# Will this change to a Trainium2 kernel pass its check?

The kernel runs 3 model parts in a row (olmo, olmoed, whisper) on the 8 cores of one Trainium2 chip. It is written with Tile and Bass and kept as a source tree under src/, which a build step joins into one file. The check builds it, runs it in the instruction-level simulator with the race detector on, and compares the outputs with a reference. The source before the change passes.

## The change

~~~diff
--- a/src/olmo/ffn.py
+++ b/src/olmo/ffn.py
@@ -43,15 +43,15 @@
     weight = lambda m: k.wd[m // 2][:, m % 2, 512 * n : 512 * (n + 1)]
     contract(k, ps[:], hidden, weight, ms, ms[0] == 0, ms[-1] == FT - 1)
 def down_copy(k, ps, i, n, copy):
-    last = copy(k.part[i][n][:], ps[:])
+    copy(k.part[i][n][:], ps[:])
     k.ex.send(k.part_all[i][:, 512 * n : 512 * (n + 1)], k.part[i][n][:], f"part{i}", rearrange="R (S t) f -> S (R t) f")
-    return last
 def down_by_arrival(k, i, banks, copies):
     ps = [k.bank(b, [P, 512], F32, "dn") for b in banks]
     for q in range(FT // 2):
         for n in range(4):
             down_sum(k, ps[n], i, n, range(2 * q, 2 * q + 2))
-    return [down_copy(k, ps[n], i, n, copies[n]) for n in range(4)][-1]
+    for n in range(4):
+        down_copy(k, ps[n], i, n, copies[n])
 def down_units(k, i, banks, copies):
     def half(n, h):
         k.fill.flush()
--- a/src/olmo/final.py
+++ b/src/olmo/final.py
@@ -16,5 +16,5 @@
     tot = k.bank(bank, [P, 1], F32, "ft")
     k.nc.tensor.matmul(tot[:], k.blk[:], st[:, 0:1], start=True, stop=True)
     inv_rms(k, st[:, 1:2], tot[:], EPS, 1.0 / D)
-    return k.nc.vector.scalar_tensor_tensor(out=out, in0=t, scalar=st[:, 1:2], in1=k.late[:, i, :], op0=ALU.mult, op1=ALU.add)
+    k.nc.vector.scalar_tensor_tensor(out=out, in0=t, scalar=st[:, 1:2], in1=k.late[:, i, :], op0=ALU.mult, op1=ALU.add)
 
--- a/src/olmo/plan.py
+++ b/src/olmo/plan.py
@@ -31,7 +31,7 @@
     sets=("ssq0", "ssq1", "mix0", "mix1"),
     reuse={
         "y0": "ssq0", "sums": "ssq0", "rows1": "ssq0", "y1": "ssq1", "part1": "ssq1",
-        "part0": "mix0", "parts": "mix0", "x": "mix1", "x2": "mix1",
+        "part0": "mix0", "parts": "mix0", "hidden": "mix0", "x": "mix1", "x2": "mix1",
     },
 )
 def flat(t):
--- a/src/olmo/stages.py
+++ b/src/olmo/stages.py
@@ -120,17 +120,18 @@
 def first_sums(k):
     k.tile("late", [P, 4, CW], F32, area="over", at=24)
     k.part = [[k.tile(f"part{i}_{n}", [P, 512], area="over", at=12 + 4 * i + n) for n in range(4)] for i in range(NT)]
-    sent = down_by_arrival(k, 0, (0, 1, 2, 3), copies(k, "ADAD"))
+    down_by_arrival(k, 0, (0, 1, 2, 3), copies(k, "ADAD"))
     k.ex.arrive("part0")
-    return sent
+    return k.ex.let_go(*(t[0:1, 0:1] for t in k.part[0]))
 def first_rows(k, next_x):
     gate_up(k, 1, range(6, 10))
     square_rows(k, fold_partials(k, 0, 1), 0)
     own_sums(k, 0, 0)
     own_rows(k, 0)
     gate_up(k, 1, (10,))
-    sent = norm_and_add(k, 0, 2, k.tile("rows0", [P, CW])[:])
+    norm_and_add(k, 0, 2, k.tile("rows0", [P, CW])[:])
     rows_to_all(k, k.rows0[:], next_x)
+    sent = k.ex.let_go(k.rows0[0:1, 0:1])
     gate_up(k, 1, range(11, 14))
     k.nc.scalar.preload_act_table_set("silu_and_others")
     finish_hidden(k, 1, range(14, KT))
--- a/src/olmoed/experts.py
+++ b/src/olmoed/experts.py
@@ -25,7 +25,7 @@
     sum_squares(k, k.rstd2[:], k.x2, k.tile("sq_junk2", [T, D], area="tail")[:])
     inv_rms(k, k.rstd2[:], k.rstd2[:], EPS, 1.0 / D)
     nc.scalar.preload_act_table_set("silu_and_others")
-    nc.scalar.copy(out=k.tile("x2_cols", [T, DT], area="late")[:], in_=k.x2[:, of_member(k, DT, TEAM)])
+    nc.scalar.copy(out=k.tile("x2_cols", [T, DT], area="cols")[:], in_=k.x2[:, of_member(k, DT, TEAM)])
 def gate_up_half(k, c, wait=0):
     for n, (ps, name) in enumerate(((k.ps_g, "w_gate"), (k.ps_u, "w_up"))):
         if n:
--- a/src/olmoed/loads.py
+++ b/src/olmoed/loads.py
@@ -1,7 +1,6 @@
 from src.common.rope import angle_load
 from src.common.stream import Load, as_row
 from src.olmoed.config import D, DC, DT, F, HL, KT, X, XC, XT
-DEPTH = 4
 def small_load(k):
     ins = k.ins
     k.maps("w", "wd")
--- a/src/olmoed/plan.py
+++ b/src/olmoed/plan.py
@@ -19,18 +19,16 @@
     "over_c": Span("rest", 4, 8),
     "slots": Span("rest", 22.5, 3.5),
     "out": Span("rest", 26, 4),
-    "over_b": Span("rest", 26, over=("out",)),
-    "late": Span("rest", 26, over=("out", "over_b")),
+    "over_b": Span("rest", 26, 12.75, over=("out",)),
+    "late": Span("rest", 26, 12.75, over=("out", "over_b")),
+    "cols": Span("rest", 38.75, 1),
 }
 TURN = (0, 1, 2, 3, 4)
 BANK = {"warm": 5, "sums0": 6, "sums1": 7}
 def receive(k, before):
     k.st_every = before.ssq_all[0]
     k.parts, k.x2, k.x2_tile = flat(before.y_all1), flat(before.mix_all0), before.mix_all0
+    k.hid_all = k.parts.rearrange("p (r f) -> p r f", r=TEAM)
 OVERFLOW = Phase("over_c", {"over_every": ([128, CORES, F],)}, sets=("over",))
-HIDDEN = Phase(
-    "hidden",
-    {"hid_all": ([128, TEAM, F],), "halves": ([T, CORES, DT],)},
-    sets=("hidden", "y"),
-)
+SUMS = Phase("hidden", {"halves": ([T, CORES, DT],)}, sets=("y",))
 
--- a/src/olmoed/stages.py
+++ b/src/olmoed/stages.py
@@ -6,7 +6,7 @@
 from src.olmoed.config import DC, F, T
 from src.olmoed.constants import own_tokens, spread_expert_gain, spread_gates, spread_input_gain
 from src.olmoed.experts import exchange_hidden, gate_up_half, gather_tokens, hidden, token_rms
-from src.olmoed.loads import DEPTH, down_loads
+from src.olmoed.loads import down_loads
 from src.olmoed.outproj import send_partial_rows, send_residual_rows
 from src.olmoed.qkv import input_rms, project, transpose_x
 from src.olmoed.routing import assign_slots, count_tokens, slot_scales, slots_on_partitions
@@ -52,7 +52,7 @@
     k.ps_g, k.ps_u = k.turn([128, F]), k.turn([128, F])
     k.ps_last = [k.turn([128, F // 2]) for _ in range(2)]
     gate_up_half(k, 0)
-    k.stream(down_loads(k), depth=DEPTH)
+    k.stream(down_loads(k))
     slot_scales(k)
     gate_up_half(k, 1, wait=WAIT_UP)
     hidden(k)
--- a/src/schedule.py
+++ b/src/schedule.py
@@ -21,7 +21,6 @@
     run_olmoed(olmo, olmoed, whisper)
     run_whisper(whisper)
 def run_olmo(olmo, olmoed):
-    load = lambda loads: olmoed.stream(loads, depth=olmoed_loads.DEPTH)
     with olmo.ex.phase(olmo_plan.PHASE, [*olmo_plan.PHASE.tiles(olmo), olmoed.x]):
         olmo_stages.start(olmo)
         olmo_stages.queries_and_keys(olmo)
@@ -31,25 +30,25 @@
         olmoed_constants(olmoed)
         olmoed.stream([olmoed_loads.small_load(olmoed)])
         olmo_stages.hidden(olmo)
-        olmo_stages.first_sums(olmo)
-        load(olmoed_loads.attention_loads(olmoed))
-        olmo_stages.first_rows(olmo, olmoed.x)
-        load(olmoed_loads.expert_loads(olmoed))
+        sent = olmo_stages.first_sums(olmo)
+        loads = olmoed_loads.attention_loads(olmoed)
+        olmoed.stream(loads[:5], behind=sent)
+        sent = olmo_stages.first_rows(olmo, olmoed.x)
+        olmoed.stream(loads[5:] + olmoed_loads.expert_loads(olmoed), behind=sent)
         olmoed.fill = olmo.fill
         olmoed_plan.receive(olmoed, olmo)
         olmoed_stages.prepare(olmoed)
         olmoed_stages.attention(olmoed)
         olmoed_stages.partial_rows(olmoed)
-        load(olmoed_loads.late_expert_loads(olmoed))
+        olmoed.stream(olmoed_loads.late_expert_loads(olmoed))
         olmoed_stages.finished_rows(olmoed)
         store(olmo, olmo.out[0:P, :], olmoed.x[:])
         olmo_stages.last_rows(olmo)
+        olmoed_stages.experts(olmoed)
 def run_olmoed(olmo, olmoed, whisper):
-    shared = olmoed_plan.HIDDEN.tiles(olmoed)
+    store_slots(olmo, olmo.out[P:, :], olmo.out_all)
     overflow(olmoed)
-    with olmoed.ex.phase(olmoed_plan.HIDDEN, shared):
-        olmoed_stages.experts(olmoed)
-        store_slots(olmo, olmo.out[P:, :], olmo.out_all)
+    with olmoed.ex.phase(olmoed_plan.SUMS, olmoed_plan.SUMS.tiles(olmoed)):
         masks_on_pool(whisper)
         vector_tiles(whisper)
         whisper.stream(whisper_loads.first_loads(whisper))
~~~

## Review

The diff moves experts(olmoed) into the olmo phase, before store_slots and overflow, and adds "hidden" to the reuse map of src/olmo/plan.py. The question at the hunk of src/schedule.py is what order of phases, stores and stages surrounds the moved call.

~~~text
$ cat -n src/schedule.py | sed -n '1,75p'
1	from src.common.handover import add_halves, store, store_slots, sums_to_all
2	from src.common.isa import P
3	from src.olmo import plan as olmo_plan
4	from src.olmo import stages as olmo_stages
5	from src.olmo.config import D
6	from src.olmoed import loads as olmoed_loads
7	from src.olmoed import plan as olmoed_plan
8	from src.olmoed import stages as olmoed_stages
9	from src.olmoed.constants import constants as olmoed_constants
10	from src.olmoed.down import down
11	from src.olmoed.overflow import overflow
12	from src.whisper import loads as whisper_loads
13	from src.whisper import plan as whisper_plan
14	from src.whisper import stages as whisper_stages
15	from src.whisper.masks import masks_on_pool
16	from src.whisper.vectors import vector_tiles
17	def run(olmo, olmoed, whisper):
18	    for k in (olmoed, whisper):
19	        k.tile("x", [P, D], area="x")
20	    run_olmo(olmo, olmoed)
21	    run_olmoed(olmo, olmoed, whisper)
22	    run_whisper(whisper)
23	def run_olmo(olmo, olmoed):
24	    load = lambda loads: olmoed.stream(loads, depth=olmoed_loads.DEPTH)
25	    with olmo.ex.phase(olmo_plan.PHASE, [*olmo_plan.PHASE.tiles(olmo), olmoed.x]):
26	        olmo_stages.start(olmo)
27	        olmo_stages.queries_and_keys(olmo)
28	        olmo_stages.attention(olmo)
29	        olmo_stages.second_attention(olmo)
30	        olmo_stages.output_projection(olmo)
31	        olmoed_constants(olmoed)
32	        olmoed.stream([olmoed_loads.small_load(olmoed)])
33	        olmo_stages.hidden(olmo)
34	        olmo_stages.first_sums(olmo)
35	        load(olmoed_loads.attention_loads(olmoed))
36	        olmo_stages.first_rows(olmo, olmoed.x)
37	        load(olmoed_loads.expert_loads(olmoed))
38	        olmoed.fill = olmo.fill
39	        olmoed_plan.receive(olmoed, olmo)
40	        olmoed_stages.prepare(olmoed)
41	        olmoed_stages.attention(olmoed)
42	        olmoed_stages.partial_rows(olmoed)
43	        load(olmoed_loads.late_expert_loads(olmoed))
44	        olmoed_stages.finished_rows(olmoed)
45	        store(olmo, olmo.out[0:P, :], olmoed.x[:])
46	        olmo_stages.last_rows(olmo)
47	def run_olmoed(olmo, olmoed, whisper):
48	    shared = olmoed_plan.HIDDEN.tiles(olmoed)
49	    overflow(olmoed)
50	    with olmoed.ex.phase(olmoed_plan.HIDDEN, shared):
51	        olmoed_stages.experts(olmoed)
52	        store_slots(olmo, olmo.out[P:, :], olmo.out_all)
53	        masks_on_pool(whisper)
54	        vector_tiles(whisper)
55	        whisper.stream(whisper_loads.first_loads(whisper))
56	        down(olmoed)
57	        sums_to_all(olmoed, olmoed.y, olmoed.halves)
58	    arrived = add_halves(olmoed, olmoed.halves, whisper.x)
59	    whisper.stream(whisper_loads.input_loads(whisper), behind=arrived)
60	    store(olmoed, olmoed.out[:, :], whisper.x[:])
61	def run_whisper(whisper):
62	    with whisper.ex.phase(whisper_plan.PHASE, whisper_stages.receive_buffers(whisper)):
63	        whisper_stages.start(whisper)
64	        whisper_stages.self_attention_half(whisper)
65	        whisper_stages.cross_attention_half(whisper)
66	        whisper_stages.last_half(whisper)
67	    store(whisper, whisper.out[:, :], whisper.recf[:].rearrange("t r c -> t (r c)"), whisper.nc.sync)
~~~

The printed order puts experts(olmoed) at line 51 inside the hidden phase, after overflow at line 49; the change puts it before both. The question at the plan.py hunk is which tiles, semaphore sets and reuse entries the olmo phase declares.

~~~text
$ cat -n src/olmo/plan.py | sed -n '1,60p'
1	from src.common.arena import Span
2	from src.common.exchange import Phase
3	from src.common.isa import BF, CORES, F32, P
4	from src.olmo.config import CW, H, YW
5	AREAS = {
6	    "gate_up": Span("low"),
7	    "attn": Span("mid", 0, 12),
8	    "down": Span("mid", over=("attn",)),
9	    "x": Span("high", 0, 8),
10	    "xT": Span("high", 8, 8),
11	    "rope": Span("high", 16, 14),
12	    "rows": Span("high", 30, 2),
13	    "over": Span("turn"),
14	    "const": Span("const", 4.5, 1.25),
15	    "recv": Span("rest", 4, 18.5),
16	    "small": Span("rest", 30),
17	}
18	GU_BANKS = ((0, 1, 2, 3), (4, 5, 6, 7))
19	PHASE = Phase(
20	    "recv",
21	    {
22	        "y_all0": ([P, CORES, YW], F32),
23	        "y_all1": ([P, CORES, YW], F32),
24	        "y_own0": ([P, YW], F32),
25	        "y_own1": ([P, YW], F32),
26	        "ssq_all0": ([2 * CORES, P], F32),
27	        "ssq_all1": ([2 * CORES, P], F32),
28	        "mix_all0": ([P, CORES, H, P],),
29	        "mix_all1": ([P, CORES, H, P],),
30	    },
31	    sets=("ssq0", "ssq1", "mix0", "mix1"),
32	    reuse={
33	        "y0": "ssq0", "sums": "ssq0", "rows1": "ssq0", "y1": "ssq1", "part1": "ssq1",
34	        "part0": "mix0", "parts": "mix0", "x": "mix1", "x2": "mix1",
35	    },
36	)
37	def flat(t):
38	    t = t[:].rearrange("p r c -> p (r c)").bitcast(BF) if len(t.shape) == 3 else t[:].rearrange("p r h t -> p (r h t)")
39	    return t[:, 0 : CORES * CW]
40	def receive_again(k):
41	    k.part_all = [flat(k.mix_all0), flat(k.y_all0)]
42	    k.out_all = k.mix_all1[:].rearrange("p r h t -> p r (h t)")
43	DEPTH = 4
~~~

The olmo phase has four sets; "part0" and "parts" already share "mix0", and "hidden" would join them there. The question is how src/common/exchange.py, imported at line 2, maps a reused name to semaphores.

~~~text
$ cat -n src/common/exchange.py | sed -n '1,80p'
1	from contextlib import contextmanager
2	from typing import NamedTuple
3	import concourse.bass as bass
4	from src.common.isa import BF, CHIP, CORES, ENG
5	from src.common.route import ALL_ENGINES, ARMS, PORTS, Core, port_rows
6	GATHER = "R p f -> S p R f"
7	GATHER_ROWS = "R p f -> S (R p) f"
8	class Phase(NamedTuple):
9	    area: str
10	    buffers: dict
11	    sets: tuple
12	    reuse: dict = {}
13	    def tiles(self, k):
14	        return [k.tile(name, shape, *(dtype or (BF,)), area=self.area) for name, (shape, *dtype) in self.buffers.items()]
15	class Exchange:
16	    def __init__(self, tc):
17	        self.tc, self.cc, self.phases = tc, None, 0
18	    @contextmanager
19	    def phase(self, phase, shared):
20	        self.phases += 1
21	        with self.tc.collective(replica_groups=CHIP, shared_outs=[t[:] for t in shared], sems=len(phase.sets)) as self.cc:
22	            self.sems, self.reuse = dict(zip(phase.sets, self.cc.sems)), phase.reuse
23	            self.sent, self.opened, self.arrived, self.counts = {}, {}, {}, {}
24	            yield
25	    def _sem(self, name):
26	        own = self.reuse.get(name, name)
27	        if name not in self.opened:
28	            before = [n for n in self.opened if self.reuse.get(n, n) == own]
29	            between = lambda n: self.opened[n] > self.arrived[before[-1]] and n in self.arrived
30	            assert not before or any(between(n) for n in self.sent if n not in before), f"{name}: semaphore of {before[-1]} in use"
31	            self.opened[name] = len(self.opened) + len(self.arrived)
32	        return self.sems[own]
33	    def _await(self, name, inc, dsts):
34	        sem = self._sem(name)
35	        self.cc.wait_inc(sem, inc, acquire=dsts)
36	        self.arrived[name] = len(self.opened) + len(self.arrived)
37	        self.counts[name] = inc + max((n for other, n in self.counts.items() if self._sem(other) is sem), default=0)
38	    def send(self, dst, src, name, **pattern):
39	        assert name not in self.arrived, f"{name} has arrived"
40	        sem, (incs, dsts) = self._sem(name), self.sent.setdefault(name, ([], []))
41	        incs.append(self.cc.remote_dma_broadcast_einops(dst, src, remote_sem=sem, **pattern))
42	        dsts.append(dst)
43	    def arrive(self, name):
44	        incs, dsts = self.sent[name]
45	        self._await(name, sum(incs), dsts)
46	    def swap(self, dst, src, name, **pattern):
47	        self.send(dst, src, name, **pattern)
48	        self.arrive(name)
49	    def let_go(self, *places):
50	        return [self.tc.nc.gpsimd.tensor_copy(place, place) for place in places][-1]
51	    def gate(self, name):
52	        assert self.phases == 1, "only the first phase starts at 0"
53	        return self._sem(name).sem, self.counts[name]
54	    def _arms(self):
55	        for arm in self.tc.SwitchCoreId(engines=[ENG.Pool], n=ARMS):
56	            yield Core(arm)
57	    def to_rank0(self, slots, name):
58	        sem = self._sem(name)
59	        for core in self._arms():
60	            if core.rank:
61	                to, slot = core.peer(0), slots[:, core.rank, :]
62	                self.cc.remote_dma(slot, slots[:, 0, :], remote_sem=sem, pid=to.pid, routing_id=to.rid, dma_engine_mask=to.mask)
63	            else:
64	                total = sum(core.mask(r, 0).bit_count() for r in range(1, CORES))
65	                self.cc.wait_inc(sem, total, acquire=[slots[:, 1:, :]])
66	    def to_pair(self, moves, name, acquire):
67	        sem, share = self._sem(name), PORTS // len(moves)
68	        for core in self._arms():
69	            assert core.peer(core.rank ^ 1).mask == ALL_ENGINES
70	            dsts = [core.dst(core.rank ^ 1, dst, sem) for dst, _ in moves]
71	            masks = [((1 << share) - 1) << (share * i) for i in range(len(moves))]
72	            self.cc.remote_dma_fused([
73	                bass.RemoteDMATransfer(dma_engine_mask=mask, srcs=[bass.Src(src)], dsts=[dst])
74	                for mask, dst, (_, src) in zip(masks, dsts, moves)
75	            ])
76	        self._await(name, PORTS, acquire)
77	    def to_team(self, every, src, name, team):
78	        sem, busy = self._sem(name), 4
79	        for core in self._arms():
80	            me, pieces = core.rank % team, [[] for _ in range(PORTS)]
~~~

Lines 25-37 share one semaphore by name and assert that an exchange outside the reused chain was opened and arrived in between; lines 49-50 make let_go a Pool copy of each place. Whether "hidden" gets such a gap after "parts" depends on src/olmoed/stages.py: which stages stand before experts?

~~~text
$ cat -n src/olmoed/stages.py | sed -n '1,75p'
1	from src.common.isa import F32
2	from src.common.products import keep_warm
3	from src.olmoed.attention import (
4	    attend, norm_factors, raw_scores, rotation_tables, row_sum, send_row_sums, turn_heads, value_rows,
5	)
6	from src.olmoed.config import DC, F, T
7	from src.olmoed.constants import own_tokens, spread_expert_gain, spread_gates, spread_input_gain
8	from src.olmoed.experts import exchange_hidden, gate_up_half, gather_tokens, hidden, token_rms
9	from src.olmoed.loads import DEPTH, down_loads
10	from src.olmoed.outproj import send_partial_rows, send_residual_rows
11	from src.olmoed.qkv import input_rms, project, transpose_x
12	from src.olmoed.routing import assign_slots, count_tokens, slot_scales, slots_on_partitions
13	WAIT_UP = 8
14	def prepare(k):
15	    own_tokens(k)
16	    spread_input_gain(k)
17	    rotation_tables(k)
18	    k.tile("st", [T, 2], F32, "early")
19	    k.maps("qk")
20	def attention(k):
21	    transpose_x(k)
22	    input_rms(k)
23	    k.ps_qk, k.ps_v = [k.turn([T, DC]) for _ in range(2)], k.turn([T, DC])
24	    for i, w in enumerate((k.w_q, k.w_k)):
25	        project(k, k.ps_qk[i][:], w)
26	        row_sum(k, i)
27	    send_row_sums(k)
28	    for i in range(2):
29	        turn_heads(k, i)
30	    project(k, k.ps_v[:], k.w_v)
31	    value_rows(k)
32	    k.fill.emit(1)
33	    raw_scores(k)
34	    k.fill.emit(3)
35	    norm_factors(k)
36	    k.fill.emit(3)
37	    attend(k)
38	def partial_rows(k):
39	    send_partial_rows(k)
40	    k.fill.drain()
41	    spread_gates(k)
42	    spread_expert_gain(k)
43	    assign_slots(k)
44	    slots_on_partitions(k)
45	    count_tokens(k)
46	def finished_rows(k):
47	    send_residual_rows(k)
48	def experts(k):
49	    keep_warm(k, 10, "warm")
50	    gather_tokens(k)
51	    token_rms(k)
52	    k.ps_g, k.ps_u = k.turn([128, F]), k.turn([128, F])
53	    k.ps_last = [k.turn([128, F // 2]) for _ in range(2)]
54	    gate_up_half(k, 0)
55	    k.stream(down_loads(k), depth=DEPTH)
56	    slot_scales(k)
57	    gate_up_half(k, 1, wait=WAIT_UP)
58	    hidden(k)
59	    exchange_hidden(k)
60	    keep_warm(k, 46, "warm")
~~~

Line 59 runs exchange_hidden after slot_scales, and lines 43-45 assign and count slots before it. Those lines did not show the exchange names. Which exchanges are issued, and where are hid_all, x2_tile, x2_cols, over_every, parts, out_all and the overflow and late areas used over src?

~~~text
$ grep -rnE 'ex\.(send|swap|arrive|gate|to_[a-z0-9]+)\(|hid_all|x2_tile|x2_cols|over_every|out_all|\.parts\b|"(cols|late|over_b|over_c)"' src
src/olmoed/down.py:8:    add_to(k, ps_y, k.half_ident[:], k.x2_cols, start=True)
src/olmoed/down.py:10:    dns = [k.tile(f"dn{n}", [128, DT], area="late") for n in range(2)]
src/olmoed/down.py:34:    k.tile("y", [T, DT], area="late")
src/olmoed/down.py:40:    blocks = [k.hid_all[:, TEAM - 1, 128 * i + s.start : 128 * (i + 1)] for i in range(4)]
src/olmoed/down.py:51:    hid = k.hid_all[:, r, 128 * i + CAP * x : 128 * i + CAP * (x + 1)]
src/olmoed/experts.py:11:    k.hT = [k.tile(f"hT{n}", [128, 4, XC * CAP], area="late") for n in range(4)]
src/olmoed/experts.py:21:            p.signal("emptied", out, [k.hT[n], banks[n], *([k.x2_tile, k.take, k.gm] if n == 3 else ())])
src/olmoed/experts.py:28:    nc.scalar.copy(out=k.tile("x2_cols", [T, DT], area="late")[:], in_=k.x2[:, of_member(k, DT, TEAM)])
src/olmoed/experts.py:47:    act, hid = k.tile("act", [128, F], F32, "late"), k.tile("hid", [128, F], area="late")
src/olmoed/experts.py:55:    k.tile("hidT", [128, 4, 128], area="late")
src/olmoed/experts.py:60:    k.nc.scalar.copy(out=k.hid_all[:, of_member(k, 1, TEAM)], in_=src.unsqueeze(1))
src/olmoed/experts.py:61:    k.ex.to_team(k.hid_all, src, "hidden", TEAM)
src/olmoed/overflow.py:27:            k.ex.swap(k.over_every[:], hidT[:].rearrange("p k t -> p (k t)"), "over", repeat=GATHER)
src/olmoed/overflow.py:29:            out=team[:].rearrange("p r k t -> p r (k t)"), in_=k.over_every[:, of_team(k, TEAM, TEAM)]
src/olmoed/overflow.py:39:    hT = k.tile("over_hT", [128, KT, T], area="over_b")
src/olmoed/overflow.py:45:    rstd = k.tile("over_rstd", [T, 1], F32, "over_b")
src/olmoed/overflow.py:46:    sum_squares(k, rstd[:], k.x2, k.tile("over_junk", [T, D], area="over_b")[:])
src/olmoed/overflow.py:48:    gate = k.tile("over_gate", [T, XC], F32, "over_b")
src/olmoed/overflow.py:62:    act, hid = k.tile("over_act", [T, F], F32, "over_b"), k.tile("over_hid", [T, F], area="over_b")
src/olmoed/overflow.py:67:    hidT = k.tile("over_hidT", [128, 4, T], area="over_b")
src/olmoed/plan.py:19:    "over_c": Span("rest", 4, 8),
src/olmoed/plan.py:22:    "over_b": Span("rest", 26, over=("out",)),
src/olmoed/plan.py:23:    "late": Span("rest", 26, over=("out", "over_b")),
src/olmoed/plan.py:29:    k.parts, k.x2, k.x2_tile = flat(before.y_all1), flat(before.mix_all0), before.mix_all0
src/olmoed/plan.py:30:OVERFLOW = Phase("over_c", {"over_every": ([128, CORES, F],)}, sets=("over",))
src/olmoed/plan.py:33:    {"hid_all": ([128, TEAM, F],), "halves": ([T, CORES, DT],)},
src/olmoed/outproj.py:8:    k.ex.swap(k.parts, part[:], "parts", rearrange="R (S a) f -> S (R a) f")
src/olmoed/outproj.py:11:    terms = [(t[:].rearrange("p a i -> p (a i)"), src) for t, src in ((k.own, k.x), (k.rowsel, k.parts))]
src/olmoed/outproj.py:14:    k.ex.swap(k.x2, rows[0 : TR * STEP : STEP], "x2", repeat=GATHER_ROWS)
src/olmoed/loads.py:14:        *angle_load(k, "rows", 1).parts,
src/whisper/cross_attn.py:40:    k.ex.to_pair(swapped, "maxima", [k.mrec[:]])
src/whisper/cross_attn.py:90:    k.ex.to_pair([(k.orec[:], oth[:])], "outputs", [k.orec[:]])
src/whisper/cross_attn.py:101:    k.ex.swap(k.recmA[:, 0:8 * HALF].rearrange("p (r t) -> p r t", r=8), k.mixA[:], "mixA", repeat=GATHER)
src/whisper/cross_attn.py:105:    k.ex.swap(k.recmB[:, 0:16 * HALF].rearrange("p (r c) -> p r c", r=8), k.mixB[:].rearrange("p t b -> p (t b)"), "mixB", repeat=GATHER)
src/whisper/cross_attn.py:120:    k.ex.swap(k.rec2[:], pay[:], "x2", repeat=GATHER)
src/whisper/mlp.py:16:    k.ex.to_rank0(k.recf[:], "rows")
src/whisper/mlp.py:41:        k.ex.swap(k.recd[h], part[:], f"down{h}", rearrange="R p S f -> S p R f")
src/whisper/self_attn.py:71:    k.ex.swap(k.recs, k.mix[:].rearrange("p t b -> p (t b)"), "mix", repeat=GATHER)
src/whisper/self_attn.py:81:    k.ex.swap(k.rec1[:], pay[:], "x1", repeat=GATHER)
src/schedule.py:52:        store_slots(olmo, olmo.out[P:, :], olmo.out_all)
(57 lines in all)
~~~

The stages file defines experts after finished_rows, and src/schedule.py line 49 runs overflow(olmoed). The question, from the import at its line 11, is which tiles, phase and branch src/olmoed/overflow.py uses, and what it reads that the moved experts stage now precedes.

~~~text
$ cat -n src/olmoed/overflow.py | sed -n '1,60p'
1	from src.common.exchange import GATHER
2	from src.common.isa import AF, ALU, BF, F32, bcast_mid
3	from src.common.norms import inv_rms, sum_squares
4	from src.common.place import of_team
5	from src.common.products import contract, transposed
6	from src.common.stream import by_partition
7	from src.olmoed.config import CAP, D, DT, EPS, F, KT, T, TEAM, XC, XT
8	from src.olmoed.experts import gathered
9	from src.olmoed.plan import OVERFLOW
10	def overflow(k):
11	    nc = k.nc
12	    k.tile("over", [T, DT], area="slots")
13	    nc.gpsimd.memset(k.over[:], 0.0)
14	    most = nc.values_load(k.top_count[0:1, 0:1], min_val=0, max_val=T)
15	    with k.tc.If(most > CAP):
16	        overflow_body(k)
17	    nc.scalar.preload_act_table_set("natural_log_exp_and_others")
18	def overflow_body(k):
19	    token_inputs(k)
20	    stage = [k.tile(f"over_w{i}", [128, 8, F], area="over_a") for i in range(2)]
21	    team = k.tile("over_team", [128, TEAM, 4, T], area="over_a")
22	    shared = OVERFLOW.tiles(k)
23	    ps = k.bank("sums0", [T, DT], name="ps_y")
24	    for e in range(XC):
25	        hidT = hidden_rows(k, e, stage)
26	        with k.ex.phase(OVERFLOW, shared):
27	            k.ex.swap(k.over_every[:], hidT[:].rearrange("p k t -> p (k t)"), "over", repeat=GATHER)
28	        k.nc.scalar.copy(
29	            out=team[:].rearrange("p r k t -> p r (k t)"), in_=k.over_every[:, of_team(k, TEAM, TEAM)]
30	        )
31	        for r in range(TEAM):
32	            w = stage[r % 2][:, 0:4]
33	            k.stream.now(w, by_partition(k.ins["w_down"][XC * r + e]), k.nc.scalar)
34	            edges = (e == 0 and r == 0, e == XC - 1 and r == TEAM - 1)
35	            contract(k, ps[:], lambda i: team[:, r, i], lambda i: w[:, i], range(4), *edges)
36	    k.nc.vector.tensor_copy(out=k.over[:], in_=ps[:])
37	def token_inputs(k):
38	    nc = k.nc
39	    hT = k.tile("over_hT", [128, KT, T], area="over_b")
40	    for n in range(4):
41	        ps, ks = k.turn([128, 4, T]), slice(4 * n, 4 * n + 4)
42	        for i in range(4):
43	            gathered(k, n, i, k.c.ident[:], ps[:, i])
44	        nc.vector.tensor_tensor(out=hT[:, ks], in0=ps[:], in1=bcast_mid(k.gm[:, ks], T), op=ALU.mult)
45	    rstd = k.tile("over_rstd", [T, 1], F32, "over_b")
46	    sum_squares(k, rstd[:], k.x2, k.tile("over_junk", [T, D], area="over_b")[:])
47	    inv_rms(k, rstd[:], rstd[:], EPS, 1.0 / D)
48	    gate = k.tile("over_gate", [T, XC], F32, "over_b")
49	    nc.vector.scalar_tensor_tensor(
50	        out=gate[:], in0=k.slot[:, XT:], scalar=float(CAP), in1=k.gates[:, XT:], op0=ALU.is_ge, op1=ALU.mult
51	    )
52	    nc.vector.tensor_scalar(out=gate[:], in0=gate[:], scalar1=rstd[:], scalar2=None, op0=ALU.mult)
53	def hidden_rows(k, e, stage):
54	    nc, pair = k.nc, []
55	    for n in ("w_gate", "w_up"):
56	        ps = k.turn([T, F])
57	        for c, w in enumerate(stage):
58	            src = k.ins[n][e].rearrange("(c i p j) f -> c p i (j f)", c=2, i=4, j=2)[c]
59	            k.stream.now(w[:].rearrange("p (i j) f -> p i (j f)", i=4), src, nc.scalar)
60	            contract(k, ps[:], lambda j: k.over_hT[:, 8 * c + j], lambda j: w[:, j], range(8), c == 0, c == 1)
~~~

overflow.py lines 22-30 place over_every in area over_c, and down.py lines 40 and 51 still read hid_all after it. The change makes hid_all a view of parts, which plan line 29 takes from y_all1. The question is which spans over_c, over_a, hidden, slots and late occupy.

~~~text
$ cat -n src/olmoed/plan.py | sed -n '1,40p'
1	from src.common.arena import Span
2	from src.common.exchange import Phase
3	from src.common.isa import CORES
4	from src.olmo.plan import flat
5	from src.olmoed.config import DT, F, T, TEAM
6	AREAS = {
7	    "gu0": Span("low"),
8	    "attn": Span("high"),
9	    "gu1": Span("mid", 0, 64, over=("attn",)),
10	    "const": Span("const", 5.75, 2.25),
11	    "early": Span("low", 0, 16, over=("gu0",)),
12	    "xT": Span("turn", 0, 4),
13	    "junk": Span("turn", 12, 4),
14	    "rows": Span("turn", 20, 4),
15	    "hidden": Span("turn", 0, 12, over=("xT",)),
16	    "over_a": Span("turn", 12, over=("junk", "rows")),
17	    "tail": Span("turn", 12, over=("junk", "rows", "over_a")),
18	    "x": Span("rest", 0, 4),
19	    "over_c": Span("rest", 4, 8),
20	    "slots": Span("rest", 22.5, 3.5),
21	    "out": Span("rest", 26, 4),
22	    "over_b": Span("rest", 26, over=("out",)),
23	    "late": Span("rest", 26, over=("out", "over_b")),
24	}
25	TURN = (0, 1, 2, 3, 4)
26	BANK = {"warm": 5, "sums0": 6, "sums1": 7}
27	def receive(k, before):
28	    k.st_every = before.ssq_all[0]
29	    k.parts, k.x2, k.x2_tile = flat(before.y_all1), flat(before.mix_all0), before.mix_all0
30	OVERFLOW = Phase("over_c", {"over_every": ([128, CORES, F],)}, sets=("over",))
31	HIDDEN = Phase(
32	    "hidden",
33	    {"hid_all": ([128, TEAM, F],), "halves": ([T, CORES, DT],)},
34	    sets=("hidden", "y"),
35	)
~~~

The areas are spans of several zones, and line 19 of src/olmoed/plan.py puts over_c at 4 of zone rest with size 8. The question is what the unit of a Span is, which file places tiles, and what F and the other sizes are.

~~~text
$ grep -rnE '^ *(CW|YW|H|F|D|T|TEAM|CAP|XC|XT|DT|TR|P|CORES|KT|FT|NT|DC)\b.*=|class Span|def (tile|claim|release|over|place|bank|turn)\(|\brelease|^ *[A-Z, ]+ = [0-9]|KB|1024' src
src/olmoed/config.py:2:T = 128
src/olmoed/config.py:3:D = 2048
src/olmoed/config.py:4:DC = D // CORES
src/olmoed/config.py:5:TR = T // CORES
src/olmoed/config.py:6:HL = 2
src/olmoed/config.py:7:HD = 128
src/olmoed/config.py:8:X = 32
src/olmoed/config.py:9:XC = X // CORES
src/olmoed/config.py:10:TEAM = 4
src/olmoed/config.py:11:XT = XC * TEAM
src/olmoed/config.py:12:DT = D // TEAM
src/olmoed/config.py:13:F = 512
src/olmoed/config.py:14:CAP = 32
src/olmoed/config.py:15:KT = D // 128
src/olmoed/config.py:16:EPS = 1e-05
src/olmoed/config.py:18:STEP = 7
src/olmoed/loads.py:4:DEPTH = 4
src/whisper/config.py:2:T = 96
src/whisper/config.py:3:D = 1280
src/whisper/config.py:4:KT = 10
src/whisper/config.py:5:KEYS = 768
src/whisper/config.py:6:NKT = 6
src/whisper/config.py:7:COLS = 160
src/whisper/config.py:8:GH = 5
src/whisper/config.py:10:HALF = 48
src/whisper/config.py:11:HID = 640
src/whisper/config.py:12:EPS = 1e-5
src/whisper/config.py:13:PAD = 32
src/common/isa.py:9:P = 128
src/common/isa.py:10:CORES = 8
src/common/arena.py:5:KIB = 1024
src/common/arena.py:8:class Span(NamedTuple):
src/common/arena.py:26:    def tile(self, name, shape, dtype=BF, at=None):
src/common/arena.py:46:    def bank(self, i, shape, dtype=F32, name="ps"):
src/common/arena.py:51:    def tile(self, at, shape, dtype=F32, name="ps"):
src/common/route.py:5:ARMS = 128
src/common/route.py:24:PORTS = 16
src/common/stream.py:3:LANES = 8
src/common/rope.py:4:HALF = 64
src/common/program.py:20:    def tile(self, name, shape, dtype=BF, area="small", at=None):
(56 lines in all)
~~~

Plan line 19 puts over_c at rest 4 with size 8, the start of recv (rest 4, 18.5), and its span names no earlier area as over. The tile code was listed in src/common/arena.py. The question there is how a new tile is placed on the same bytes as an older tile, such as y_all1.

~~~text
$ cat -n src/common/arena.py | sed -n '1,75p'
1	from itertools import combinations, cycle
2	from typing import NamedTuple
3	from concourse import mybir
4	from src.common.isa import BF, F32, PSUM
5	KIB = 1024
6	ZONES = {"low": (0, 64), "mid": (64, 32), "high": (96, 32), "turn": (128, 32), "const": (160, 8), "rest": (168, 39.75)}
7	BANK_BYTES = 2048
8	class Span(NamedTuple):
9	    zone: str
10	    lo: float = 0
11	    size: float | None = None
12	    over: tuple = ()
13	    def range(self):
14	        start, whole = ZONES[self.zone]
15	        first = int((start + self.lo) * KIB)
16	        return first, first + int((whole - self.lo if self.size is None else self.size) * KIB)
17	def check_areas(layer, spans):
18	    for m, n in combinations(spans, 2):
19	        (a, b), (c, d) = spans[m].range(), spans[n].range()
20	        assert b <= c or d <= a or m in spans[n].over or n in spans[m].over, f"{layer}: areas {m} and {n} share bytes"
21	class Area:
22	    def __init__(self, pool, name, span):
23	        self.pool, self.name, self.places = pool, name, {}
24	        self.lo, self.hi = span.range()
25	        self.next = self.lo
26	    def tile(self, name, shape, dtype=BF, at=None):
27	        size = mybir.dt.size(dtype)
28	        for n in shape[1:]:
29	            size *= n
30	        size = -(-size // 32) * 32
31	        if at is not None:
32	            offset = self.lo + int(at * KIB)
33	        else:
34	            offset, room = self.places.setdefault(name, (self.next, size))
35	            assert size <= room, f"{name}: the first tile of this name was smaller"
36	            self.next = max(self.next, offset + room)
37	        assert self.lo <= offset and offset + size <= self.hi, f"{name}: area {self.name} is {offset + size - self.hi} bytes too small"
38	        return self.pool.tile(shape, dtype, name=name, tag=f"{name}_{offset}", offset=offset)
39	class Arena:
40	    def __init__(self, tc, stack):
41	        self.sbuf = stack.enter_context(tc.tile_pool(name="arena", bufs=1))
42	        self.psum = stack.enter_context(tc.tile_pool(name="banks", bufs=1, space=PSUM))
43	    def areas(self, layer, spans):
44	        check_areas(layer, spans)
45	        return {name: Area(self.sbuf, f"{layer}.{name}", span) for name, span in spans.items()}
46	    def bank(self, i, shape, dtype=F32, name="ps"):
47	        return self.psum.tile(shape, dtype, name=f"{name}_b{i}", tag=f"{name}_b{i}", offset=BANK_BYTES * i)
48	class Banks:
49	    def __init__(self, arena, names, turn):
50	        self.arena, self.names, self.turn = arena, names, cycle(turn)
51	    def tile(self, at, shape, dtype=F32, name="ps"):
52	        return self.arena.bank(self.names.get(at, at), shape, dtype, name)
53	    def next(self, shape, dtype=F32):
54	        return self.arena.bank(next(self.turn), shape, dtype)
~~~

The earlier grep put reads of hid_all at src/olmoed/down.py lines 40 and 51 and x2_cols at line 8, all after overflow in schedule order. The question is which instructions read hid_all and whether they run outside any condition.

~~~text
$ cat -n src/olmoed/down.py | sed -n '1,60p'
1	from src.common.isa import BF
2	from src.common.products import copies, transposed
3	from src.olmoed.config import CAP, DT, T, TEAM, XC, XT
4	HALF = DT // 2
5	def down(k):
6	    nc = k.nc
7	    ps_y = [k.bank(f"sums{n}", [T, HALF], name="ps_y") for n in range(2)]
8	    add_to(k, ps_y, k.half_ident[:], k.x2_cols, start=True)
9	    add_to(k, ps_y, k.c.ident[:], k.over)
10	    dns = [k.tile(f"dn{n}", [128, DT], area="late") for n in range(2)]
11	    steps = last_expert_by_token(k)
12	    next(steps)
13	    for r in range(TEAM - 1):
14	        ps = k.turn([128, DT])
15	        for i in range(4):
16	            for x in range(XC):
17	                expert_rows(k, ps[:], r, x, i)
18	        if r == 0:
19	            by_token = next(steps)
20	        (nc.scalar.copy if r % 2 else nc.vector.tensor_copy)(out=dns[r % 2][:], in_=ps[:])
21	        if r:
22	            add_tokens(k, ps_y, r - 1, dns[(r - 1) % 2])
23	    r = TEAM - 1
24	    ps = k.turn([128, DT])
25	    for i in range(4):
26	        for x in range(XC - 1):
27	            expert_rows(k, ps[:], r, x, i)
28	    add_tokens(k, ps_y, r - 1, dns[(r - 1) % 2])
29	    rows, dn = slice(0, CAP * (XC - 1)), dns[r % 2]
30	    nc.vector.tensor_copy(out=dn[rows], in_=ps[rows])
31	    for i in range(4):
32	        add_to(k, ps_y, by_token[:, i], k.wd[XT - 1, i])
33	    add_to(k, ps_y, k.put[rows, r], dn[rows], stop=True)
34	    k.tile("y", [T, DT], area="late")
35	    for n, copy in enumerate(copies(k, "DA")):
36	        copy(out=k.y[:, HALF * n : HALF * (n + 1)], in_=ps_y[n][:])
37	def last_expert_by_token(k):
38	    nc, s = k.nc, slice(CAP * (XC - 1), CAP * XC)
39	    rows = k.tile("last_rows", [128, 4, 128], area="tail")
40	    blocks = [k.hid_all[:, TEAM - 1, 128 * i + s.start : 128 * (i + 1)] for i in range(4)]
41	    transposed(k, rows[s], k.turn([128, 4, 128], BF)[s], blocks, nc.vector.tensor_copy)
42	    yield
43	    ps = k.turn([128, 4, T])
44	    for i in range(4):
45	        nc.tensor.matmul(ps[:, i], lhsT=rows[s, i], rhs=k.put[s, TEAM - 1], start=True, stop=True)
46	    out = k.tile("last_by_token", [128, 4, T], area="tail")
47	    nc.scalar.copy(out=out[:], in_=ps[:])
48	    yield out
49	def expert_rows(k, ps, r, x, i):
50	    s = slice(CAP * x, CAP * (x + 1))
51	    hid = k.hid_all[:, r, 128 * i + CAP * x : 128 * i + CAP * (x + 1)]
52	    k.nc.tensor.matmul(ps[s, :], lhsT=hid, rhs=k.wd[XC * r + x, i], start=(i == 0), stop=(i == 3))
53	def add_tokens(k, ps_y, r, dn):
54	    add_to(k, ps_y, k.put[:, r], dn, stop=(r == TEAM - 1))
55	def add_to(k, ps_y, lhsT, rhs, start=False, stop=False):
56	    for n in range(2):
57	        k.nc.tensor.matmul(ps_y[n][:], lhsT=lhsT, rhs=rhs[:, HALF * n : HALF * (n + 1)], start=start, stop=stop)
~~~

Arena line 38 hands a fixed offset and tag to pool.tile; down.py lines 40, 51 and 52 read hid_all on the tensor engine outside any If, after overflow. The printed lines did not show what pool.tile does on overlap. Which lines of the docs say when an overlapping tile is released?

~~~text
$ grep -rnE 'overlap|after.{0,12}releas|releas.{0,40}(read|tile|access)|stale|another (tile|tensor)|use.after' docs
(library or docs, not printed)
~~~

The arena lines did not show any release of an older tile, and the diff's experts hunk moves x2_cols out of late. From the earlier grep, lines 21 and 60-61 of src/olmoed/experts.py signal x2_tile, take and gm and write hid_all. Which tiles does experts read or write that overflow may still need?

~~~text
$ cat -n src/olmoed/experts.py | sed -n '1,62p'
1	from src.common.isa import AF, ALU, BF, F32, bcast_mid
2	from src.common.norms import inv_rms, sum_squares
3	from src.common.order import Pipeline
4	from src.common.place import of_member
5	from src.common.products import copies, keep_warm, transposed
6	from src.olmoed.config import CAP, D, DT, EPS, F, T, TEAM, XC
7	def gathered(k, n, i, rhs, ps):
8	    b, j = divmod(4 * n + i, 2)
9	    return k.nc.tensor.matmul(ps, lhsT=k.x2[:, 256 * b + j : 256 * (b + 1) : 2], rhs=rhs, start=True, stop=True)
10	def gather_tokens(k):
11	    k.hT = [k.tile(f"hT{n}", [128, 4, XC * CAP], area="late") for n in range(4)]
12	    banks = [k.turn([128, 4, 128]) for _ in range(4)]
13	    with Pipeline(k, "gather", "filled", "emptied") as p:
14	        for n in range(4):
15	            for i in range(4):
16	                mm = gathered(k, n, i, k.take[:], banks[n][:, i])
17	            p.signal("filled", mm)
18	            p.wait(k.nc.vector, "filled")
19	            gain = bcast_mid(k.gm[:, 4 * n : 4 * n + 4], 128)
20	            out = k.nc.vector.tensor_tensor(out=k.hT[n][:], in0=banks[n][:], in1=gain, op=ALU.mult)
21	            p.signal("emptied", out, [k.hT[n], banks[n], *([k.x2_tile, k.take, k.gm] if n == 3 else ())])
22	def token_rms(k):
23	    nc = k.nc
24	    k.tile("rstd2", [T, 1], F32, "slots")
25	    sum_squares(k, k.rstd2[:], k.x2, k.tile("sq_junk2", [T, D], area="tail")[:])
26	    inv_rms(k, k.rstd2[:], k.rstd2[:], EPS, 1.0 / D)
27	    nc.scalar.preload_act_table_set("silu_and_others")
28	    nc.scalar.copy(out=k.tile("x2_cols", [T, DT], area="late")[:], in_=k.x2[:, of_member(k, DT, TEAM)])
29	def gate_up_half(k, c, wait=0):
30	    for n, (ps, name) in enumerate(((k.ps_g, "w_gate"), (k.ps_u, "w_up"))):
31	        if n:
32	            keep_warm(k, wait, "warm")
33	        alone = [(j, XC - 1, h) for h in range(2) for j in range(8)] if n and c else []
34	        order = [(j, e, h) for j in range(8) for e in range(XC) for h in range(2)]
35	        for j, e, h in [x for x in order if x not in alone] + alone:
36	            s, split = slice(CAP * e, CAP * (e + 1)), n == 1 and e == XC - 1
37	            if h and not split:
38	                continue
39	            cols = slice(F // 2 * h, F // 2 * (h + 1)) if split else slice(0, F)
40	            k.nc.tensor.matmul(
41	                (k.ps_last[h] if split else ps)[s, :],
42	                lhsT=k.hT[2 * c + j // 4][:, j % 4, s], rhs=k.w[name, e, c, j // 2][:, j % 2, cols],
43	                start=(c == 0 and j == 0), stop=(c == 1 and j == 7),
44	            )
45	def hidden(k):
46	    nc = k.nc
47	    act, hid = k.tile("act", [128, F], F32, "late"), k.tile("hid", [128, F], area="late")
48	    nc.scalar.activation(out=act[:], in_=k.ps_g[:], func=AF.Silu, scale=k.r_slot[:])
49	    most, last = slice(0, CAP * (XC - 1)), slice(CAP * (XC - 1), CAP * XC)
50	    left, right = slice(0, F // 2), slice(F // 2, F)
51	    for rows, cols, ps in ((most, slice(0, F), k.ps_u), (last, left, k.ps_last[0]), (last, right, k.ps_last[1])):
52	        nc.vector.scalar_tensor_tensor(
53	            out=hid[rows, cols], in0=ps[rows], scalar=k.gr_slot[rows], in1=act[rows, cols], op0=ALU.mult, op1=ALU.mult
54	        )
55	    k.tile("hidT", [128, 4, 128], area="late")
56	    for n, copy in enumerate(copies(k, "DA")):
57	        transposed(k, k.hidT[:, 2 * n : 2 * n + 2], k.turn([128, 2, 128], BF), [hid[:, 256 * n + i : 256 * (n + 1) : 2] for i in range(2)], copy)
58	def exchange_hidden(k):
59	    src = k.hidT[:].rearrange("p k c -> p (k c)")
60	    k.nc.scalar.copy(out=k.hid_all[:, of_member(k, 1, TEAM)], in_=src.unsqueeze(1))
61	    k.ex.to_team(k.hid_all, src, "hidden", TEAM)
~~~

The last result showed experts.py lines 60-61 writing hid_all, and the docs search named docs/trainium-docs/programming-models/02-tile.md lines 48 and 63: tiles placed by offset are allowed to overlap, and the first write of such a tile is held back until every tile written earlier on its bytes has been used for the last time; if a tile is written ahead of an If and used in it, and the If also writes another tile on those bytes, the compile deadlocks, since the bytes stay with the first tile up to the end of the If. The lib code was not read. The question is whether the build finds over_every and hid_all waiting on each other.

## Verdict

1. The change turns hid_all into a view of y_all1 and runs experts before overflow. Before, hid_all lay in area hidden (turn 0 to 12), clear of over_c, and experts followed overflow.
2. over_c is rest 4 to 12 (olmoed/plan.py:19). over_every has 8 x 512 x 2 bytes = 8 KiB, so it fills that span. recv also starts at rest 4 (olmo/plan.py:15). y_all1 is its second buffer; YW was not read, but flat needs 4 KiB of each y_all, and the 18.5 KiB of recv likely leave y_all1 at about rest 8 to 12. It likely lies under over_every.
3. experts.py:60-61 write hid_all before the If of overflow.py:15. overflow.py:27 writes over_every inside it. down.py:40 and 51-52 read hid_all after it.
4. The first write of over_every must wait for the release of y_all1, which comes after reads that stand behind the If. Likely a cycle, found at build even if no token overflows. This risk weighs most.
5. x2_cols moves to rest 38.75, clear of over_b and late, now capped at 12.75 KiB; whether both fit was not computed.
6. "hidden" joins "parts" on mix0. outproj.py:14 swaps "x2" on mix1 in between, which the assertion of exchange.py:30 accepts.
7. Open: gm, which overflow still reads, after the signal of experts.py:21; the let_go copies and the send order; the stream depth, whose code was not read.

Forecast: deadlock.

## The check

~~~text
tile_stack_olmo_olmoed_whisper.py: 49 modules, 2260 lines
E   concourse.bass_interp.DeadlockException: Deadlock detected!
E   Tile over_every_3057 (needed by I-3020, BassTileConditionalBlock from src/olmoed/overflow.py:15) is waiting for a slot of tag 'over_every_176128' of pool 'arena' (bufs=1); live tiles on the bytes of that tag's free slots: y_all1_113.
E   If tiles on the same bytes must be live at the same time, give one of them other bytes, for example with offset= or a larger ring window.
Core 0 deadlocked waiting for tile slot over_every_3057 (space=SB, bytes=1048576, tag=Some("over_every_176128_arena_95")) in I-3020
(cores stuck: [0]; every core's waits and its program are in check.log)
1 failed
~~~

## Finding the cause

The message shows over_every of tag 176128, which is (168 + 4) x 1024 bytes, waiting on y_all1, which hid_all now views. A new place for over_every is one cure to try. Which tile declarations in src/ use the turn zone, the areas xT, junk, rows, tail, hidden, over and early, or take, gm and put?

~~~text
$ grep -rnE '"(turn|const|early)"|area="(xT|junk|rows|tail|hidden|over|over_a|early|slots|out)"|, "(xT|junk|rows|tail|hidden|over|over_a|early|slots|out)"|tile\("(take|gm|put)|"hidden"' src
src/olmoed/stages.py:18:    k.tile("st", [T, 2], F32, "early")
src/olmoed/down.py:39:    rows = k.tile("last_rows", [128, 4, 128], area="tail")
src/olmoed/down.py:46:    out = k.tile("last_by_token", [128, 4, T], area="tail")
src/olmoed/experts.py:24:    k.tile("rstd2", [T, 1], F32, "slots")
src/olmoed/experts.py:25:    sum_squares(k, k.rstd2[:], k.x2, k.tile("sq_junk2", [T, D], area="tail")[:])
src/olmoed/experts.py:61:    k.ex.to_team(k.hid_all, src, "hidden", TEAM)
src/olmoed/routing.py:6:    mask = k.tile("mask", [T, n], area="early")
src/olmoed/routing.py:10:    slot = k.tile("slot", [T, n], F32, "slots")
src/olmoed/routing.py:13:    take = k.tile("take_all", [T, n, CAP], area="early")
src/olmoed/routing.py:16:    nc.vector.tensor_copy(out=k.tile("take", [T, XC * CAP], area="slots")[:], in_=own)
src/olmoed/routing.py:17:    nc.vector.tensor_copy(out=k.tile("take_f", [T, XC * CAP], F32, "slots")[:], in_=own)
src/olmoed/routing.py:20:    put, blocks = k.tile("put", [128, TEAM, T], area="slots"), [flat[:, r * 128 : (r + 1) * 128] for r in range(TEAM)]
src/olmoed/routing.py:24:    mask = k.tile("count_mask", [16, 8 * X], area="early")
src/olmoed/routing.py:30:    count = k.tile("count", [1, X], F32, "early")
src/olmoed/routing.py:32:    nc.vector.tensor_reduce(out=k.tile("top_count", [1, 1], I32, "slots")[:], in_=count[:], axis=AX.X, op=ALU.max)
src/olmoed/routing.py:35:    cols = k.tile("slot_cols", [T, XC + 1], F32, "slots")
src/olmoed/routing.py:40:    nc.vector.tensor_copy(out=k.tile("r_slot", [128, 1], F32, "slots")[:], in_=ps[:, XC : XC + 1])
src/olmoed/routing.py:41:    k.tile("gr_slot", [128, 1], F32, "slots")
src/olmoed/overflow.py:12:    k.tile("over", [T, DT], area="slots")
src/olmoed/overflow.py:20:    stage = [k.tile(f"over_w{i}", [128, 8, F], area="over_a") for i in range(2)]
src/olmoed/overflow.py:21:    team = k.tile("over_team", [128, TEAM, 4, T], area="over_a")
src/olmoed/overflow.py:27:            k.ex.swap(k.over_every[:], hidT[:].rearrange("p k t -> p (k t)"), "over", repeat=GATHER)
src/olmoed/constants.py:8:    diagonal(g, k.tile("half_ident", [128, 128], area="const")[:], 0.5)
src/olmoed/constants.py:9:    triangle(g, k.tile("before", [128, 128], area="const")[:], 1.0, 0.0, lower=False, strict=True)
src/olmoed/constants.py:11:        k.tile("iota", [128, CAP], F32, "const")[:], pattern=[[1, CAP]], base=0, channel_multiplier=0,
src/olmoed/constants.py:14:    selector(g, k.tile("statsel", [2 * CORES, 2], F32, "const")[:], 2, fill=1.0 / D)
src/olmoed/constants.py:15:    g.tensor_copy(k.tile("all_k", [2 * CORES, T], F32, "const")[:], k.statsel[:, 1:2].to_broadcast([2 * CORES, T]))
src/olmoed/constants.py:16:    g.memset(k.tile("rowsel", [128, TR, STEP], area="const")[:], 0.0)
src/olmoed/constants.py:18:    g.memset(k.tile("own", [128, TR, STEP], area="const")[:], 0.0)
src/olmoed/constants.py:24:    k.nc.vector.tensor_copy(out=k.tile("ga", [128, KT], F32, "const")[:], in_=ps[:].rearrange("p b f -> p (b f)"))
src/olmoed/constants.py:28:    k.nc.vector.tensor_copy(out=k.tile("gm", [128, KT], F32, "const")[:], in_=ps[:].rearrange("p n f -> p (n f)"))
src/olmoed/constants.py:32:    every = k.tile("gates_all", [T, X], F32, "early")
src/olmoed/constants.py:34:    k.tile("gates", [T, XT + XC], F32, "slots")
src/olmoed/plan.py:10:    "const": Span("const", 5.75, 2.25),
src/olmoed/plan.py:11:    "early": Span("low", 0, 16, over=("gu0",)),
src/olmoed/plan.py:12:    "xT": Span("turn", 0, 4),
src/olmoed/plan.py:13:    "junk": Span("turn", 12, 4),
src/olmoed/plan.py:14:    "rows": Span("turn", 20, 4),
src/olmoed/plan.py:15:    "hidden": Span("turn", 0, 12, over=("xT",)),
src/olmoed/plan.py:16:    "over_a": Span("turn", 12, over=("junk", "rows")),
(116 lines in all)
~~~

The earlier grep put gm, take and x2_tile in the signal at experts.py line 21, and overflow.py lines 43-44 read gm and x2 after it. Whether anything takes their bytes was left open. Which lines of src/ create, signal or release these tiles?

~~~text
$ grep -rnE 'emptied|release|k\.gm\b|k\.take\b|k\.put\b|"gm"|"take"|"put"|tile_release|k\.x2\b' src
src/olmoed/down.py:33:    add_to(k, ps_y, k.put[rows, r], dn[rows], stop=True)
src/olmoed/down.py:45:        nc.tensor.matmul(ps[:, i], lhsT=rows[s, i], rhs=k.put[s, TEAM - 1], start=True, stop=True)
src/olmoed/down.py:54:    add_to(k, ps_y, k.put[:, r], dn, stop=(r == TEAM - 1))
src/olmoed/experts.py:9:    return k.nc.tensor.matmul(ps, lhsT=k.x2[:, 256 * b + j : 256 * (b + 1) : 2], rhs=rhs, start=True, stop=True)
src/olmoed/experts.py:13:    with Pipeline(k, "gather", "filled", "emptied") as p:
src/olmoed/experts.py:16:                mm = gathered(k, n, i, k.take[:], banks[n][:, i])
src/olmoed/experts.py:19:            gain = bcast_mid(k.gm[:, 4 * n : 4 * n + 4], 128)
src/olmoed/experts.py:21:            p.signal("emptied", out, [k.hT[n], banks[n], *([k.x2_tile, k.take, k.gm] if n == 3 else ())])
src/olmoed/experts.py:25:    sum_squares(k, k.rstd2[:], k.x2, k.tile("sq_junk2", [T, D], area="tail")[:])
src/olmoed/experts.py:28:    nc.scalar.copy(out=k.tile("x2_cols", [T, DT], area="cols")[:], in_=k.x2[:, of_member(k, DT, TEAM)])
src/olmoed/routing.py:16:    nc.vector.tensor_copy(out=k.tile("take", [T, XC * CAP], area="slots")[:], in_=own)
src/olmoed/routing.py:20:    put, blocks = k.tile("put", [128, TEAM, T], area="slots"), [flat[:, r * 128 : (r + 1) * 128] for r in range(TEAM)]
src/olmoed/overflow.py:44:        nc.vector.tensor_tensor(out=hT[:, ks], in0=ps[:], in1=bcast_mid(k.gm[:, ks], T), op=ALU.mult)
src/olmoed/overflow.py:46:    sum_squares(k, rstd[:], k.x2, k.tile("over_junk", [T, D], area="over_b")[:])
src/olmoed/constants.py:28:    k.nc.vector.tensor_copy(out=k.tile("gm", [128, KT], F32, "const")[:], in_=ps[:].rearrange("p n f -> p (n f)"))
src/olmoed/plan.py:30:    k.parts, k.x2, k.x2_tile = flat(before.y_all1), flat(before.mix_all0), before.mix_all0
src/olmoed/outproj.py:14:    k.ex.swap(k.x2, rows[0 : TR * STEP : STEP], "x2", repeat=GATHER_ROWS)
src/whisper/mlp.py:15:    k.nc.vector.tensor_tensor(k.recf[:, 0, :], ps[0:T, 0:COLS], k.x2[:], ALU.add)
src/olmo/final.py:13:    k.nc.vector.tensor_tensor(out=k.late[:, 2 + i, :], in0=y, in1=k.gm[:], op=ALU.mult)
src/olmo/constants.py:26:    ps = k.bank(bank, [P, CW], F32, "gm")
src/olmo/constants.py:28:    k.nc.scalar.copy(k.tile("gm", [P, CW])[:], ps[:])
~~~

The experts lines signal x2_tile, take and gm through a Pipeline imported from src/common/order.py at their line 3; its meaning is still open. The question is whether signal gives up the tiles it lists, which would matter to overflow's later reads.

~~~text
$ cat -n src/common/order.py | sed -n '1,60p'
1	from concourse import mybir
2	class Pipeline:
3	    def __init__(self, k, name, *hops):
4	        self.sems = {h: k.tc.alloc_semaphore(f"{name}_{h}") for h in hops}
5	        self.count, self.done = dict.fromkeys(hops, 0), {}
6	        self.section = k.tc.tile_critical(name=name, done=self.done)
7	    def __enter__(self):
8	        self.section.__enter__()
9	        return self
10	    def __exit__(self, *error):
11	        for hop, n in self.count.items():
12	            self.done.setdefault((self.sems[hop], n), [])
13	        return self.section.__exit__(*error)
14	    def signal(self, hop, instruction, tiles=()):
15	        instruction.then_inc(self.sems[hop], 1)
16	        self.count[hop] += 1
17	        if tiles:
18	            self.done[self.sems[hop], self.count[hop]] = list(tiles)
19	    def wait(self, engine, hop, count=None):
20	        engine.wait_ge(self.sems[hop], self.count[hop] if count is None else count)
21	class Fill:
22	    def __init__(self):
23	        self.units, self.late = [], []
24	    def add(self, fn, *args):
25	        self.units.append((fn, args))
26	    def emit(self, n):
27	        for _ in range(min(n, len(self.units))):
28	            fn, args = self.units.pop(0)
29	            fn(*args)
30	    def drain(self):
31	        self.emit(len(self.units))
32	        self.flush()
33	    def later(self, fn, *args, **how):
34	        self.late.append((fn, args, how))
35	    def flush(self):
36	        while self.late:
37	            fn, args, how = self.late.pop(0)
38	            fn(*args, **how)
39	def follow(tc, later, earlier, why):
40	    sync = mybir.DependencyInfo(mybir.DependencyClass.Sync, mybir.DependencyReason.DATA)
41	    tc.add_manual_dep(later, earlier.ins.name, sync, reason=why)
42	def apart(k, a, b, why):
43	    k.tc.declare_no_dep(a.ins, b.ins, reason=why)
~~~

Pipeline.signal adds an increment to the instruction and records which tiles a semaphore count covers, and take and gm lie in slots and const, apart from late. The down loads now stand before overflow too, by the diff's order. The question is which bytes src/olmoed/loads.py gives them, against area over_a and a possible turn place for over_every.

~~~text
$ cat -n src/olmoed/loads.py | sed -n '1,75p'
1	from src.common.rope import angle_load
2	from src.common.stream import Load, as_row
3	from src.olmoed.config import D, DC, DT, F, HL, KT, X, XC, XT
4	def small_load(k):
5	    ins = k.ins
6	    k.maps("w", "wd")
7	    k.tile("g_a_rows", [16, 4, 8, 4], area="rows")
8	    k.tile("gate_rows", [16, 8, X], area="rows")
9	    k.tile("g_m_rows", [16, 8, 8, 2], area="rows")
10	    k.tile("gqk_row", [1, 2, DC], area="rows")
11	    return Load(
12	        (k.g_a_rows, ins["g_a"].rearrange("(b a j f) -> a b j f", b=4, a=16, j=8)),
13	        *angle_load(k, "rows", 1).parts,
14	        (k.gate_rows, ins["gates"].rearrange("(a j) f -> a j f", a=16)),
15	        *((k.gqk_row, k.gqk_row[:, i], as_row(ins[g])) for i, g in enumerate(("g_qn", "g_kn"))),
16	        (k.g_m_rows, ins["g_m"].rearrange("(n a j f) -> a n j f", n=8, a=16, j=8)),
17	    )
18	def gate_up_loads(k, c, names, experts=range(XC)):
19	    loads = []
20	    for n in names:
21	        for e in experts:
22	            at = 8 * e + 32 * (n == "w_up")
23	            src = k.ins[n][e].rearrange("(c i p j) f -> c i p j f", c=2, i=4, j=2)
24	            for i in range(4):
25	                t = k.w[n, e, c, i] = k.tile(f"{n}{e}_{c}{i}", [128, 2, F], area=f"gu{c}", at=at + 2 * i)
26	                loads.append(Load((t, src[c, i])))
27	    return loads
28	def down_loads(k):
29	    loads = []
30	    for x in range(XT):
31	        src = k.ins["w_down"][x].rearrange("(h p j) f -> h p j f", h=2, j=2)
32	        for h in range(2):
33	            t = k.tile(f"wd{x}_{h}", [128, 2, DT], area="gu0", at=4 * x + 2 * h)
34	            loads.append(Load((t, src[h])))
35	            for j in range(2):
36	                k.wd[x, 2 * h + j] = t[:, j]
37	    return loads
38	def head_loads(k, name):
39	    src, w, loads = k.ins[name].rearrange("(b p i) n -> b p i n", b=4, i=4), [], []
40	    for b in range(4):
41	        t = k.tile(f"{name}_{b}", [128, 4, DC], area="attn")
42	        loads.append(Load((t, src[b])))
43	        w += [t[:, i] for i in range(4)]
44	    setattr(k, name, w)
45	    return loads
46	def out_loads(k):
47	    k.w_o = [k.tile(f"w_o{h}", [128, D], area="attn") for h in range(HL)]
48	    return [Load((t, k.ins["w_o"][128 * h : 128 * h + 128, :]), piece=2048) for h, t in enumerate(k.w_o)]
49	def attention_loads(k):
50	    return [x for n in ("w_q", "w_k", "w_v") for x in head_loads(k, n)] + out_loads(k)
51	def expert_loads(k):
52	    return gate_up_loads(k, 0, ("w_gate",), (2, 3)) + gate_up_loads(k, 0, ("w_up",))
53	def late_expert_loads(k):
54	    return gate_up_loads(k, 0, ("w_gate",), (0, 1)) + gate_up_loads(k, 1, ("w_gate", "w_up"))
~~~

In the changed source halves lies in area hidden, from turn 0, and is allocated by src/schedule.py after overflow in the changed order. The question is what src/whisper/plan.py places on turn and rest, since vector_tiles and first_loads run near there.

~~~text
$ cat -n src/whisper/plan.py | sed -n '1,60p'
1	from src.common.arena import Span
2	from src.common.exchange import Phase
3	from src.common.isa import F32
4	from src.whisper.config import COLS, GH, HALF, PAD, T
5	AREAS = {
6	    "early": Span("mid", 0, 64),
7	    "later": Span("low"),
8	    "act": Span("turn", 12),
9	    "act_m": Span("turn", 0, 12),
10	    "x": Span("rest", 0, 4),
11	    "const": Span("rest", 4, 4),
12	    "act_c": Span("rest", 8, 14),
13	    "recv": Span("rest", 22),
14	}
15	EARLY = ("w_k", "w_v", "w_q", "w_ck", "w_cq", "w_o")
16	BANK = {"k0": 0, "k1": 1, "k2": 2, "t0": 3, "S0": 4, "S0a": 4, "S0b": 5, "S1": 6, "S1a": 6, "S1b": 7}
17	PHASE = Phase(
18	    "recv",
19	    {
20	        **{name: ([128, n * (8 * HALF + PAD)],) for name, n in (("recs_f", 3), ("recmA", 1), ("recmB", 2))},
21	        "rec1": ([T, 8, 86], F32),
22	        "mrec": ([T, GH], F32),
23	        "orec": ([128, GH, HALF],),
24	        "rec2": ([T, 8, 86], F32),
25	        "recd0": ([T, 8, COLS // 2],),
26	        "recd1": ([T, 8, COLS // 2],),
27	        "recf": ([T, 8, COLS],),
28	    },
29	    sets=("mix", "x1", "maxima", "outputs", "mixA", "mixB", "x2", "down0", "down1", "rows"),
30	)
31	PLAN = {
32	    "warm0": 6, "warm_a": 3, "qkvw": 4, "e3w": 14, "e4w": 17, "e5w": 2, "ln_m": 4,
33	    "e1": 14, "e2": 18, "ln_c": 3, "cq": 2, "per_pair": 2,
34	    "rescale_at": 5,
35	    "piece": 1280,
36	    "kv_order": "T00 T01 T10 T11 T20 T21 K00 T30 K01 T31 K02 K03 T40 K04 T41 K05 K06 T50 K07 T51 K08 K09 "
37	                "K10 K11 K12 K13 K14 K15 K16 K17 K18 K19 H0 H2 H4 H6 H8 "
38	                "V00 V01 V10 V11 V20 V21 V30 V31 V40 V41 V50 V51",
39	    "v_evac": "AAADDD",
40	}
~~~

The two plan files give the spans; the message names only the pair over_every and y_all1. The question for check.log is whether it lists further waits, blocked instructions or live tiles besides y_all1 at the blocked conditional of overflow.py line 15.

~~~text
$ grep -rnE 'over_every|y_all1|live tiles|waiting for|stuck|hid_all' check.log
2:Core 0, ins I-3356, InstLoadActFuncSet from src/olmoed/overflow.py:17 deadlocked waiting for instruction I-3020, BassTileConditionalBlock from src/olmoed/overflow.py:15 to start in instruction I-3356
3:Core 0, ins I-3358, InstRemoteDMABroadcastHostgenTriggerAnt from src/common/exchange.py:21 deadlocked waiting for instruction I-3333, InstRemoteWaitInc from src/common/exchange.py:35 to start in instruction I-3358
4:Core 0, ins I-3358, InstRemoteDMABroadcastHostgenTriggerAnt from src/common/exchange.py:21 deadlocked waiting for instruction I-3020, BassTileConditionalBlock from src/olmoed/overflow.py:15 to start in instruction I-3358
5:Core 0, ins I-3358, InstRemoteDMABroadcastHostgenTriggerAnt from src/common/exchange.py:21 deadlocked waiting for instruction I-3108, InstRemoteDMABroadcastHostgenTriggerAnt from src/common/exchange.py:21 to start in instruction I-3358
6:Core 0, ins I-3359, InstRegisterAlu from src/common/exchange.py:21 deadlocked waiting for instruction I-3331, InstRegisterAlu from src/common/exchange.py:21 to start in instruction I-3359
7:Core 0, ins I-3359, InstRegisterAlu from src/common/exchange.py:21 deadlocked waiting for instruction I-3332, InstRemoteDMABroadcastHostgenTriggerAnt from src/common/exchange.py:41 to start in instruction I-3359
8:Core 0, ins I-3359, InstRegisterAlu from src/common/exchange.py:21 deadlocked waiting for instruction I-3358, InstRemoteDMABroadcastHostgenTriggerAnt from src/common/exchange.py:21 to start in instruction I-3359
9:Core 0, ins I-3361, InstTensorCopy from src/whisper/masks.py:7 deadlocked waiting for instruction I-3359, InstRegisterAlu from src/common/exchange.py:21 to start in instruction I-3361
10:Core 0, ins I-3361, InstTensorCopy from src/whisper/masks.py:7 deadlocked waiting for instruction I-3108, InstRemoteDMABroadcastHostgenTriggerAnt from src/common/exchange.py:21 to start in instruction I-3361
11:Core 0, ins I-3363, InstMemset from src/common/constants.py:14 deadlocked waiting for instruction I-3361, InstTensorCopy from src/whisper/masks.py:7 to start in instruction I-3363
12:Core 0, ins I-3363, InstMemset from src/common/constants.py:14 deadlocked waiting for instruction I-3108, InstRemoteDMABroadcastHostgenTriggerAnt from src/common/exchange.py:21 to start in instruction I-3363
13:Core 0, ins I-3366, InstRegisterMove from src/common/constants.py:4 deadlocked waiting for instruction I-3363, InstMemset from src/common/constants.py:14 to start in instruction I-3366
14:Core 0, ins I-3364, InstTensorScalarAffineSelect from src/common/constants.py:4 deadlocked waiting for instruction I-3363, InstMemset from src/common/constants.py:14 to complete in instruction I-3364
15:Core 0, ins I-3364, InstTensorScalarAffineSelect from src/common/constants.py:4 deadlocked waiting for instruction I-3366, InstRegisterMove from src/common/constants.py:4 to start in instruction I-3364
[cut]
~~~

The loads lines put the down weights in gu0 of zone low, clear of turn; whisper plan lines 11-12 give rest 4 to 22 to later users, and check.log puts the blocked instruction of src/whisper/masks.py:7 behind the conditional. The question is whether over_every in turn 0 to 8, the bytes of the later halves, ends the cycle.

The message names over_every, tag 176128 = (168 + 4) x 1024, waiting in the conditional of overflow.py:15 for bytes held by y_all1. The diff's line in receive makes hid_all a view of y_all1, and src/schedule.py now runs experts before overflow. The order is: experts.py:60-61 write hid_all, overflow.py:27 writes over_every inside the If, and down.py:40 and 51-52 read hid_all after the If. over_every takes 8 x 512 x 2 = 8192 bytes of each partition, the whole of over_c at rest 4 to 12, inside recv from rest 4. The conditional cannot start before y_all1 is released, and the last reads of y_all1 stand behind the conditional. The old hid_all lay in turn 0 to 12, apart from over_c.

~~~diff
--- a/src/olmoed/plan.py
+++ b/src/olmoed/plan.py
@@ -16,7 +16,7 @@
     "over_a": Span("turn", 12, over=("junk", "rows")),
     "tail": Span("turn", 12, over=("junk", "rows", "over_a")),
     "x": Span("rest", 0, 4),
-    "over_c": Span("rest", 4, 8),
+    "over_c": Span("turn", 0, 8, over=("xT", "hidden")),
     "slots": Span("rest", 22.5, 3.5),
     "out": Span("rest", 26, 4),
     "over_b": Span("rest", 26, 12.75, over=("out",)),
~~~

The build should no longer find the conditional waiting for y_all1, since over_every moves to turn 0 to 8, where halves is first written after the conditional. The check likely passes; the remaining risk is another wait or a semaphore order hidden so far by this cycle.

~~~text
tile_stack_olmo_olmoed_whisper.py: 49 modules, 2260 lines
Relative error of output 0 in the simulator: 4.606e-03
Relative error of output 1 in the simulator: 5.824e-03
Relative error of output 2 in the simulator: 6.945e-03
1 passed
~~~

## Why

In src/olmoed/plan.py the change makes hid_all a view of y_all1, and src/schedule.py moves experts ahead of overflow. So experts.py:60-61 write hid_all before the If of overflow.py:15, overflow.py:27 writes over_every inside it, and down.py reads hid_all after it. The build stopped with over_every waiting for its slot at rest 4, and named y_all1 as the live tile on those bytes. Moving over_c alone, to turn 0 to 8, made the check pass. The runs do not test the move of experts apart from the new home of hid_all. In these runs, over_every inside the If failed on bytes of a tile written before the If and still read after it, and held where its bytes carried no such tile.

Read before the verdict: src/schedule.py:1-75, src/olmo/plan.py:1-60, src/common/exchange.py:1-80, src/olmoed/stages.py:1-75, src/olmoed/overflow.py:1-60, src/olmoed/plan.py:1-40, src/common/arena.py:1-75, src/olmoed/down.py:1-60, src/olmoed/experts.py:1-62.
